# Will this change to a Trainium2 kernel pass its check?

The kernel runs 4 model parts in a row (deberta, vae, musicgen, opt350) on the 8 cores of one Trainium2 chip. It is written with Tile and Bass and kept as a source tree under src/, which a build step joins into one file. The check builds it, runs it in the instruction-level simulator with the race detector on, and compares the outputs with a reference. The source before the change passes.

## The change

~~~diff
--- a/src/deberta/finish.py
+++ b/src/deberta/finish.py
@@ -2,10 +2,10 @@
 from src.common.norm import affine, layer_norm
 from src.common.pe import turn
 from src.deberta import config as c
-def run(kit, work):
+def run(kit):
     nc, par = kit.nc, kit.d_params
     v, vb = kit.kept["d_sum"], kit.kept["d_sumb"]
-    layer_norm(kit, v[:], vb[:], c.EPS, "d_rstd", (0, 1), work)
+    layer_norm(kit, v[:], vb[:], c.EPS, "d_rstd", (0, 1))
     y0T = kit.sb("y0T", [c.KT, c.OWN])
     affine(kit, [y0T], v, par, "g_m", "b_m")
 def by_rows(kit):
--- a/src/deberta/merge.py
+++ b/src/deberta/merge.py
@@ -2,6 +2,7 @@
 from src.common.norm import affine, layer_norm
 from src.common.pe import chain
 from src.deberta import config as c
+from src.musicgen.loads import biases
 def run(kit):
     nc, par = kit.nc, kit.d_params
     send, recv = kit.sb("d_send", [8, c.OWN]), kit.sb("d_recv", [8, c.OWN])
@@ -15,7 +16,7 @@
             kit.stream.hold(last)
         nc.vector.scalar_tensor_tensor(out=v[:, m, :], in0=acc[:], scalar=par.col("b_o", m), in1=own[:, m, :], op0=ALU.add, op1=ALU.add)
         nc.scalar.copy(vb[:, m, :], v[:, m, :])
-    layer_norm(kit, v[:], vb[:], c.EPS, "d_rstd", (4, 5))
+    layer_norm(kit, v[:], vb[:], c.EPS, "d_rstd", (4, 5), biases)
     x1, x1f = kit.sb("d_x1", [c.KT, c.OWN]), kit.sb("d_x1f", [c.KT, c.OWN], F32)
     affine(kit, [x1, x1f], v, par, "g_a", "b_a")
 
--- a/src/musicgen/loads.py
+++ b/src/musicgen/loads.py
@@ -53,5 +53,5 @@
     for w, gain in (("q", "g_a"), ("k", "g_a"), ("v", "g_a"), ("cq", "g_c"), ("up", "g_m")):
         for k in range(c.KT):
             tile = kit.kept[f"m_w{w}"][:, k, :]
-            kit.nc.gpsimd.tensor_scalar(out=tile, in0=tile, scalar1=kit.m_params.col(gain, k), scalar2=None, op0=ALU.mult)
+            kit.nc.vector.tensor_scalar(out=tile, in0=tile, scalar1=kit.m_params.col(gain, k), scalar2=None, op0=ALU.mult)
 
--- a/src/musicgen/plan.py
+++ b/src/musicgen/plan.py
@@ -4,21 +4,21 @@
 PLAN = [
     span("m_rows", 256, "d_tokens", "m_self"),
     span("m_cols", 4 * 48, "d_tokens", "v_attend"),
-    span("m_mask", 512, "d_feed", "m_self"),
-    *(span(f"m_w{n}", HEADS, "d_feed", "m_self") for n in "qkv"),
+    span("m_mask", 512, "d_attend", "m_self"),
+    *(span(f"m_w{n}", HEADS, "d_attend", "m_self") for n in "qkv"),
     span("m_wo", c.KT * ALL, "v_conv1", "m_cross"),
-    span("m_wcq", HEADS, "d_feed", "m_cross"),
-    span("m_wck", 2 * c.MT * 128, "d_feed", "m_self"),
-    span("m_wcv", 2 * c.MT * 128, "d_feed", "m_self"),
-    span("m_mem", 2 * c.MEM, "d_feed", "m_self"),
+    span("m_wcq", HEADS, "d_attend", "m_cross"),
+    span("m_wck", 2 * c.MT * 128, "d_attend", "m_self"),
+    span("m_wcv", 2 * c.MT * 128, "d_attend", "m_self"),
+    span("m_mem", 2 * c.MEM, "d_attend", "m_self"),
     span("m_memT", 2 * c.MEM, "m_self", "m_self"),
     span("m_ckT", 256, "m_self", "m_cross"),
     span("m_cv", 256, "m_self", "m_cross"),
     span("m_wco", c.KT * ALL, "v_conv2", "m_feed"),
-    span("m_wup", 2 * c.KT * c.HID, "d_feed", "m_feed"),
+    span("m_wup", 2 * c.KT * c.HID, "d_attend", "m_feed"),
     span("m_wdn", 2 * 32 * 128, "v_attend", "o_merge"),
-    span("m_b16", 64, "d_finish", "v_conv1"),
-    span("m_bias", 32, "d_finish", "m_feed"),
+    span("m_b16", 64, "d_merge", "d_feed"),
+    span("m_bias", 32, "d_merge", "m_feed"),
     span("m_x", 2 * ALL, "m_self", "o_merge"),
     span("m_xb", ALL, "m_cross", "m_feed"),
     span("m_c", ALL, "m_self", "m_feed"),
--- a/src/schedule.py
+++ b/src/schedule.py
@@ -38,8 +38,7 @@
     for params in (kit.v_params, kit.m_params, kit.o_params):
         params.turn(7)
 def by_hand(kit):
-    d_finish.run(kit, m_loads.biases)
-    m_loads.gains(kit)
+    d_finish.run(kit)
     v_conv.first(kit, v_fold.wait_1, v_fold.normed_1, v_fold.conv_1)
     m_loads.second(kit)
     v_conv.second(kit, v_fold.wait_2, v_fold.normed_2, v_fold.conv_2)
@@ -74,8 +73,8 @@
         kit.tables.ln_exp()
         kit.consts = consts.Consts(kit)
         for step in (
-            d_loads.early, d_tokens.run, d_loads.columns, d_loads.late, late_consts, v_loads.params, m_loads.params, o_loads.params,
-            d_project.run, d_attend.run, d_merge.run, v_loads.weights, m_loads.first, d_feed.run, turn_params,
+            d_loads.early, d_tokens.run, d_loads.columns, d_loads.late, late_consts, v_loads.params, m_loads.params,
+            o_loads.params, d_project.run, m_loads.first, d_attend.run, turn_params, d_merge.run, v_loads.weights, d_feed.run, m_loads.gains,
         ):
             step(kit)
         engine = mybir.EngineType
~~~

## Review

The diff moves m_loads.first ahead of d_attend.run, moves gains onto the vector engine after d_feed.run, and moves biases into d_merge. Starting from the hunk in src/musicgen/loads.py: what do first, second, biases and gains do?

~~~text
$ cat -n src/musicgen/loads.py | sed -n '1,58p'
1	from src.common.kit import ALU, BF16, F32, P
2	from src.common.params import Params
3	from src.common.pe import chain, turn
4	from src.musicgen import config as c
5	def params(kit):
6	    rows = [(n, [(0, kit.ins[f"musicgen_{n}"])], 8) for n in ("g_a", "b_a", "g_c", "b_c", "g_m", "b_m")]
7	    kit.m_params = Params(kit, "m", rows, kit.nc.gpsimd)
8	def matrix(kit, tile, name, kt, n):
9	    w = kit.sb(tile, [kt, n])
10	    kit.stream.load(w, (w[:], kit.ins[name].rearrange("(k p) n -> p k n", p=P)))
11	def first(kit):
12	    mem = kit.sb("m_mem", [c.MEM])
13	    kit.stream.load(mem, (mem[:], kit.ins["musicgen_mem"][:, :]))
14	    for n in ("ck", "cv"):
15	        matrix(kit, f"m_w{n}", f"musicgen_w_{n}", c.MT, 128)
16	    for n in ("q", "k", "v", "cq"):
17	        matrix(kit, f"m_w{n}", f"musicgen_w_{n}", c.KT, 128)
18	    matrix(kit, "m_wup", "musicgen_w_up", c.KT, c.HID)
19	    mask = kit.sb("m_mask", [P], F32)
20	    kit.nc.gpsimd.memset(mask[:], 0.0)
21	    kit.nc.gpsimd.affine_select(out=mask[:], in_=mask[:], pattern=[[-1, P]], compare_op=ALU.is_ge, fill=c.MASKED, base=0, channel_multiplier=1)
22	def second(kit):
23	    matrix(kit, "m_wo", "musicgen_w_o", c.KT, c.D)
24	def third(kit):
25	    matrix(kit, "m_wco", "musicgen_w_co", c.KT, c.D)
26	def fourth(kit):
27	    matrix(kit, "m_wdn", "musicgen_w_down", 32, 128)
28	def source(kit):
29	    nc = kit.nc
30	    mem, memT = kit.kept["m_mem"], kit.sb("m_memT", [c.MT, P])
31	    acc = kit.arena.bank(6, [c.MT, P], BF16, "memT")
32	    for k in range(c.MT):
33	        turn(kit, acc[:, k, :], mem[:, k * P : k * P + P])
34	    nc.scalar.copy(memT[:], acc[:])
35	    keys, values = kit.sb("m_ckT", [P]), kit.sb("m_cv", [P])
36	    acc = kit.arena.bank(7, [2, P], F32, "src")
37	    chain(nc, acc[:, 0, :], [(kit.kept["m_wck"][:, k, :], memT[:, k, :]) for k in range(c.MT)])
38	    chain(nc, acc[:, 1, :], [(memT[:, k, :], kit.kept["m_wcv"][:, k, :]) for k in range(c.MT)])
39	    nc.vector.tensor_copy(keys[:], acc[:, 0, :])
40	    nc.vector.tensor_copy(values[:], acc[:, 1, :])
41	def biases(kit):
42	    nc, par = kit.nc, kit.m_params
43	    b, bias = kit.sb("m_b16", [3, c.KT]), kit.sb("m_bias", [8], F32)
44	    acc = kit.arena.bank(7, [8], F32, "bias")
45	    for i, n in enumerate(("b_a", "b_c", "b_m")):
46	        nc.vector.tensor_copy(b[:, i, :], par.cols_of(n))
47	    for col, (w, at, norm) in enumerate((("q", 0, 0), ("k", 0, 0), ("v", 0, 0), ("cq", 0, 1), *(("up", m * P, 2) for m in range(4)))):
48	        chain(nc, acc[:, col : col + 1], [(kit.kept[f"m_w{w}"][:, k, at : at + P], b[:, norm, k : k + 1]) for k in range(c.KT)])
49	    nc.vector.tensor_copy(bias[:], acc[:])
50	    for col in (0, 3):
51	        nc.vector.tensor_scalar(out=bias[:, col : col + 1], in0=bias[:, col : col + 1], scalar1=0.125, scalar2=None, op0=ALU.mult)
52	def gains(kit):
53	    for w, gain in (("q", "g_a"), ("k", "g_a"), ("v", "g_a"), ("cq", "g_c"), ("up", "g_m")):
54	        for k in range(c.KT):
55	            tile = kit.kept[f"m_w{w}"][:, k, :]
56	            kit.nc.gpsimd.tensor_scalar(out=tile, in0=tile, scalar1=kit.m_params.col(gain, k), scalar2=None, op0=ALU.mult)
~~~

The loads run through kit.stream.load from first, in file lines 11-21; biases takes bank 7 and chains matmuls over the m_w tiles; gains overwrites those tiles in place. Following the src/schedule.py hunk: what surrounds these steps?

~~~text
$ cat -n src/schedule.py | sed -n '1,80p'
1	from contextlib import ExitStack
2	from concourse import mybir
3	from src.common import consts
4	from src.common.arena import Arena
5	from src.common.exchange import Exchange
6	from src.common.kit import Kit
7	from src.common.stream import Stream
8	from src.common.tables import Tables
9	from src.deberta import attend as d_attend
10	from src.deberta import feed as d_feed
11	from src.deberta import finish as d_finish
12	from src.deberta import loads as d_loads
13	from src.deberta import merge as d_merge
14	from src.deberta import plan as d_plan
15	from src.deberta import project as d_project
16	from src.deberta import tokens as d_tokens
17	from src.musicgen import attend as m_attend
18	from src.musicgen import feed as m_feed
19	from src.musicgen import finish as m_finish
20	from src.musicgen import loads as m_loads
21	from src.musicgen import plan as m_plan
22	from src.opt350 import attend as o_attend
23	from src.opt350 import feed as o_feed
24	from src.opt350 import finish as o_finish
25	from src.opt350 import loads as o_loads
26	from src.opt350 import merge as o_merge
27	from src.opt350 import plan as o_plan
28	from src.vae import attend as v_attend
29	from src.vae import conv as v_conv
30	from src.vae import finish as v_finish
31	from src.vae import fold as v_fold
32	from src.vae import loads as v_loads
33	from src.vae import mix as v_mix
34	from src.vae import plan as v_plan
35	def late_consts(kit):
36	    kit.consts.later(kit)
37	def turn_params(kit):
38	    for params in (kit.v_params, kit.m_params, kit.o_params):
39	        params.turn(7)
40	def by_hand(kit):
41	    d_finish.run(kit, m_loads.biases)
42	    m_loads.gains(kit)
43	    v_conv.first(kit, v_fold.wait_1, v_fold.normed_1, v_fold.conv_1)
44	    m_loads.second(kit)
45	    v_conv.second(kit, v_fold.wait_2, v_fold.normed_2, v_fold.conv_2)
46	    m_loads.third(kit)
47	    v_mix.run(kit, v_fold.wait_3, d_finish.by_rows)
48	    d_finish.send(kit)
49	    o_loads.first(kit)
50	    m_loads.fourth(kit)
51	    v_attend.run(kit)
52	    mixes = m_attend.self_attention(kit, own_output, m_loads.source, o_loads.zero_blocks)
53	    mixes = m_attend.cross_attention(kit, mixes, first_cache)
54	    o_loads.second(kit)
55	    m_feed.run(kit, mixes, second_cache)
56	    m_finish.hand_over(kit)
57	    o_attend.run(kit)
58	    o_merge.run(kit, m_feed.rest, m_finish.output)
59	    o_feed.run(kit)
60	    o_finish.run(kit)
61	def own_output(kit):
62	    v_attend.own(kit)
63	    v_finish.run(kit)
64	def first_cache(kit):
65	    o_loads.turn_cache(kit, 0, 12)
66	def second_cache(kit):
67	    o_loads.turn_cache(kit, 12, 24)
68	def run(tc, ins, outs):
69	    with ExitStack() as stack:
70	        kit = Kit(tc, ins, outs)
71	        kit.arena = Arena(tc, stack, consts.PLAN + d_plan.PLAN + v_plan.PLAN + m_plan.PLAN + o_plan.PLAN)
72	        kit.stream, kit.exchange = Stream(kit), Exchange(kit)
73	        kit.tables = Tables(kit)
74	        kit.tables.ln_exp()
75	        kit.consts = consts.Consts(kit)
76	        for step in (
77	            d_loads.early, d_tokens.run, d_loads.columns, d_loads.late, late_consts, v_loads.params, m_loads.params, o_loads.params,
78	            d_project.run, d_attend.run, d_merge.run, v_loads.weights, m_loads.first, d_feed.run, turn_params,
79	        ):
80	            step(kit)
~~~

The first lines showed kit.stream.load, kit.sb, kit.arena.bank and kit.kept as the shared machinery of src/musicgen/loads.py. Where are the stream, the spans and the bank calls used in src?

~~~text
$ grep -rnE 'class |def span|arena\.bank\(|stream\.(load|hold|[a-z_]+)\(|span\("d_|def bank|def sb' src
src/opt350/feed.py:8:    acc = kit.arena.bank(1, [4, 32], F32, "up")
src/opt350/feed.py:13:    acc = kit.arena.bank(2, [c.B], F32, "down")
src/opt350/merge.py:19:    acc = kit.arena.bank(0, [8, c.B], F32, "o")
src/opt350/finish.py:9:    y, rows, acc = kit.sb("y3T", [8, c.B]), kit.sb("y3rows", [c.D]), kit.arena.bank(0, [8, P], BF16, "y3")
src/opt350/loads.py:18:        kit.stream.load(dst, *((dst[:, :, h, :], kit.ins[name][:, h, :, :].rearrange("b s e -> s b e")) for h in (0, 1)))
src/opt350/loads.py:26:        acc = kit.arena.bank(6 + b // 4 % 2, [4, P], BF16, "kT")
src/deberta/tokens.py:9:        acc = kit.arena.bank(i % 4, [c.KT, P], BF16, "xT")
src/deberta/feed.py:9:        acc = kit.arena.bank(m % 4, [c.OWN], F32, "up")
src/deberta/feed.py:15:        acc = kit.arena.bank(4 + m % 4, [c.OWN], F32, "down")
src/deberta/project.py:31:        acc = kit.arena.bank((6, 7, 4)[i // 4], [4, P], F32, "v")
src/deberta/merge.py:12:        acc = kit.arena.bank(m % 4, [c.OWN], F32, "o")
src/deberta/merge.py:15:            kit.stream.hold(last)
src/deberta/plan.py:4:    span("d_rows", 256, "start", "d_finish"),
src/deberta/plan.py:5:    span("d_cols", 4 * 66, "start", "d_finish"),
src/deberta/plan.py:7:    span("d_xT", 2 * c.KT * c.WIDE, "d_tokens", "d_project"),
src/deberta/plan.py:9:    span("d_bqk", 32, "start", "d_project"),
src/deberta/plan.py:10:    span("d_pick", 256, "start", "d_project"),
src/deberta/plan.py:11:    span("d_own", 2 * c.KT * c.OWN, "d_project", "d_finish"),
src/deberta/plan.py:12:    span("d_qT", 2 * c.T, "d_project", "d_project"),
src/deberta/plan.py:13:    span("d_qA", 2 * c.T, "d_tokens", "d_attend"),
src/deberta/plan.py:14:    span("d_qB", 2 * 640, "d_tokens", "d_attend"),
src/deberta/plan.py:15:    span("d_kT", 2 * c.T, "d_project", "d_attend"),
src/deberta/plan.py:16:    span("d_v", 2 * c.T, "d_project", "d_attend"),
src/deberta/plan.py:17:    span("d_skewA", 2 * c.SKEW_A, "start", "d_attend"),
src/deberta/plan.py:18:    span("d_skewB", 2 * c.SKEW_B, "start", "d_attend"),
src/deberta/plan.py:19:    span("d_skewB0", 2 * c.T, "start", "d_attend"),
src/deberta/plan.py:20:    span("d_s", 2 * 4 * c.T, "d_attend", "d_attend"),
src/deberta/plan.py:21:    span("d_p", 2 * 2 * c.T, "d_attend", "d_attend"),
src/deberta/plan.py:22:    span("d_pT", 2 * 2 * c.T, "d_attend", "d_attend"),
src/deberta/plan.py:23:    span("d_top", 192, "d_attend", "d_attend"),
src/deberta/plan.py:24:    span("d_mix", 2 * 15 * 64, "d_attend", "d_attend"),
src/deberta/plan.py:25:    span("d_mixB", 2 * 4 * c.OWN, "d_tokens", "d_attend"),
src/deberta/plan.py:26:    span("d_send", 2 * 8 * c.OWN, "d_tokens", "d_merge"),
src/deberta/plan.py:27:    span("d_recv", 2 * 8 * c.OWN, "start", "d_merge"),
src/deberta/plan.py:28:    span("d_wo", 2 * 8 * c.D, "start", "d_merge"),
src/deberta/plan.py:31:    span("d_sum", 4 * c.KT * c.OWN, "d_merge", "d_finish"),
src/deberta/plan.py:32:    span("d_sumb", 2 * c.KT * c.OWN, "d_merge", "d_finish"),
src/deberta/plan.py:33:    span("d_rstd", 4 * c.OWN, "d_merge", "d_finish"),
src/deberta/plan.py:34:    span("d_x1", 2 * c.KT * c.OWN, "d_merge", "d_feed"),
src/deberta/plan.py:35:    span("d_x1f", 4 * c.KT * c.OWN, "d_merge", "d_feed"),
(96 lines in all)
~~~

The schedule places m_loads.first after v_loads.weights, with turn_params last of the printed steps; banks are taken by kit.arena.bank, with numbers 0-7 shared. Candidate hazards: shared bytes for the widened spans, bank 7, and stream order. How does src/common/arena.py place spans and guard banks?

~~~text
$ cat -n src/common/arena.py | sed -n '1,70p'
1	from concourse import mybir
2	from src.common.kit import P
3	SBUF_BYTES = 207 * 1024
4	BANK = 2048
5	ALIGN = 64
6	def place(entries, capacity=SBUF_BYTES):
7	    offsets, done = {}, []
8	    for name, size, first, last in sorted(entries, key=lambda e: (-e[1] * (e[3] - e[2] + 1), e[0])):
9	        size = -(-size // ALIGN) * ALIGN
10	        at = 0
11	        for o, s in sorted((o, s) for o, s, f, l in done if f <= last and first <= l):
12	            if at + size <= o:
13	                break
14	            at = max(at, o + s)
15	        if at + size > capacity:
16	            raise ValueError(f"arena: {name} ({size} bytes, stages {first} to {last}) ends at {at + size}")
17	        offsets[name] = at
18	        done.append((at, size, first, last))
19	    return offsets
20	class Arena:
21	    def __init__(self, tc, stack, entries):
22	        self.sizes = {e[0]: e[1] for e in entries}
23	        assert len(self.sizes) == len(entries), "arena: a name is planned twice"
24	        self.offsets = place(entries)
25	        self.pool = stack.enter_context(tc.sbuf_pool(name="arena", bufs=1))
26	        self.banks = stack.enter_context(tc.psum_pool(name="banks", bufs=1))
27	        self.serial = 0
28	    def sbuf(self, name, shape, dtype):
29	        base = name if name in self.offsets else name.split("#")[0]
30	        self.serial += 1
31	        return self.at(f"{name}_{self.serial}", shape, dtype, self.offsets[base], self.sizes[base])
32	    def ring(self, name, slot, shape, dtype):
33	        size = mybir.dt.size(dtype) * _count(shape)
34	        size = -(-size // 32) * 32
35	        slots = self.sizes[name] // size
36	        self.serial += 1
37	        return self.at(f"{name}_{self.serial}", shape, dtype, self.offsets[name] + slot % slots * size, size)
38	    def at(self, name, shape, dtype, offset, size):
39	        assert mybir.dt.size(dtype) * _count(shape) <= size, (name, shape, size)
40	        return self.pool.tile([P, *shape], dtype, name=name.replace("#", "_"), offset=offset)
41	    def bank(self, bank, shape, dtype, name="acc"):
42	        self.serial += 1
43	        return self.banks.tile([P, *shape], dtype, name=f"{name}_{self.serial}", offset=bank * BANK)
44	def _count(shape):
45	    n = 1
46	    for x in shape:
47	        n *= x
48	    return n
~~~

The schedule builds Stream(kit), and every m_loads.first load passes through kit.stream.load; src/deberta/merge.py:15 calls kit.stream.hold(last). What queue, semaphore or order does the stream give those loads, and what does hold attach?

~~~text
$ cat -n src/common/stream.py | sed -n '1,60p'
1	from concourse import mybir
2	from src.common.order import order, wait
3	RING = 24
4	class Stream:
5	    def __init__(self, kit):
6	        self.kit, self.nc, self.tc = kit, kit.nc, kit.tc
7	        self.sems = [kit.tc.alloc_semaphore(f"load{i}") for i in range(RING)]
8	        self.count, self.previous, self.gate = 0, None, None
9	    def hold(self, ins):
10	        self.gate = ins
11	    def load(self, tile, *parts):
12	        sem = self.sems[self.count % RING]
13	        self.count += 1
14	        with self.tc.tile_critical(done={(sem, 16 * len(parts)): [tile[:]]}, name="load") as section:
15	            for dst, src in parts:
16	                self.nc.sync.dma_start(out=dst, in_=src).then_inc(sem, 16)
17	        if self.previous is not None:
18	            order(self.kit, section, self.previous)
19	        if self.gate is not None:
20	            wait(self.kit, section, self.gate.ins)
21	            self.gate = None
22	        self.previous = section
~~~

The arena places greedily by bytes times stages and refuses past 207 KiB; the stream chains every load on the sync queue, with 24 semaphores cycled. Open hazards: capacity at d_attend, bytes taken from tiles ending at d_project, semaphore reuse, gated order, bank 7. Which spans in src/vae/plan.py start early enough to share bytes with the m_ spans?

~~~text
$ grep -rnE 'span\("[vmocki]|span\("d_[wf]|STAGES|def span|span\(f|span\("[^d]|"(start|d_tokens|d_project)", *"' src/vae/plan.py
5:    span("v_rows", 256, "d_tokens", "v_attend"),
6:    span("v_cols", 4 * 52, "d_tokens", "v_attend"),
7:    span("v_w1", c.TAPS * W, "d_feed", "v_conv1"),
8:    span("v_w2", c.TAPS * W, "d_feed", "v_conv2"),
9:    *(span(f"v_w{n}", W, "d_feed", "v_conv2") for n in "qkvo"),
10:    *(span(f"v_w{n}T", W, "v_conv1", "v_conv2") for n in "qkv"),
11:    span("v_wqk", W, "v_conv1", "v_attend"),
12:    span("v_wvo", W, "v_conv1", "v_attend"),
13:    span("v_bias", 32, "v_conv1", "v_conv2"),
14:    span("v_vec", 64, "v_conv1", "m_self"),
15:    span("v_u", 32, "v_conv1", "v_attend"),
16:    span("v_stat", 4 * 4 * 6, "v_conv1", "v_mix"),
17:    span("v_mv", 4 * 4 * 2, "v_conv1", "v_mix"),
18:    span("v_pay", 4 * 8, "v_conv1", "v_mix"),
19:    span("v_all", 4 * 64, "d_merge", "v_mix"),
20:    span("v_norm", 4 * 64, "v_conv1", "v_mix"),
21:    span("v_b1", 32, "v_conv1", "v_conv1"),
22:    span("v_total", 32, "v_conv1", "v_mix"),
23:    span("v_h", 2 * 4 * 132, "v_conv1", "v_conv2"),
24:    span("v_y", 4 * 4 * 130, "v_conv1", "v_conv2"),
25:    span("v_x2", 4 * c.C, "v_conv2", "m_self"),
26:    span("v_x2b", 2 * c.C, "v_conv2", "v_mix"),
27:    span("v_x2all", 8 * 2 * c.C, "d_feed", "v_attend"),
28:    span("v_hT", 8 * 2 * c.C, "v_mix", "v_attend"),
29:    span("v_hq", 4 * c.C, "v_mix", "v_attend"),
30:    span("v_hr", 8 * 2 * c.C, "v_mix", "v_attend"),
31:    span("v_qk", 4 * c.C, "v_attend", "v_attend"),
32:    span("v_row", 512, "v_attend", "v_attend"),
33:    span("v_small0", 32, "v_attend", "v_attend"),
34:    span("v_small1", 32, "v_attend", "v_attend"),
35:    span("v_p0", 2 * c.N, "v_attend", "v_attend"),
36:    span("v_p1", 2 * c.N, "v_attend", "v_attend"),
37:    span("v_pT", 4 * c.N, "v_attend", "v_attend"),
38:    span("v_ph", 4 * c.C, "v_attend", "v_attend"),
39:    span("y1T", 2 * c.C, "m_self", "m_self"),
40:    span("y1odd", 2 * c.C, "v_attend", "m_self"),
41:    span("y1in", 2 * 7 * c.C, "m_self", "m_cross"),
42:    span("y1rows", 2 * c.C, "m_self", "m_cross"),
~~~

The arena sorts entries by size times stage count, so sizes in bytes and stage counts decide; the deberta spans printed use c.T, c.WIDE, c.OWN, c.KT and c.D. Which lines of deberta read or allocate the tiles that end at d_project, and on which engine, so that loads issued before d_attend.run may take their bytes?

~~~text
$ grep -rnE 'd_xT|d_w|d_bqk|d_pick|d_qT|d_kT|"d_v"|^(T|WIDE|OWN|KT|D|SKEW_A|SKEW_B|HID|[A-Z_]+) *=|^    (\*\()?span\(f|d_q[AB]' src/deberta
src/deberta/tokens.py:5:    xT, evac = kit.sb("d_xT", [c.KT, c.WIDE]), Evac(kit, "v")
src/deberta/tokens.py:14:    qA, qB = kit.sb("d_qA", [c.T]), kit.sb("d_qB", [640])
src/deberta/config.py:3:BLOCKS = HID // 512
src/deberta/config.py:4:HEAD = 256
src/deberta/config.py:6:OWN = OWN_HEAD + EDGE + 128 + EDGE
src/deberta/config.py:7:MAIN = slice(OWN_HEAD + EDGE, OWN - EDGE)
src/deberta/config.py:8:WIDE = T + EDGE
src/deberta/config.py:9:EPS = 1e-5
src/deberta/config.py:10:SKEW_A = T + 9 * 128
src/deberta/config.py:11:SKEW_B = T + 3 * 128
src/deberta/feed.py:10:        chain(nc, acc[:], [(kit.kept[f"d_wup#{m // 4}"][:, k, m % 4 * P : m % 4 * P + P], x1[:, k, :]) for k in range(c.KT)])
src/deberta/feed.py:16:        chain(nc, acc[:], [(kit.kept[f"d_wdn#{k // 4}"][:, k % 4, m * P : m * P + P], hid[:, k, :]) for k in range(c.HT)])
src/deberta/project.py:6:CHUNKS = ((0, 512), (512, 512), (1024, 256))
src/deberta/project.py:9:    xT, kT, qT = kit.kept["d_xT"], kit.sb("d_kT", [c.T]), kit.sb("d_qT", [c.T])
src/deberta/project.py:10:    qA, bias = kit.kept["d_qA"], kit.kept["d_bqk"]
src/deberta/project.py:13:        chain(nc, acc[:, :n], [(kit.kept["d_wk"][:, k, :], xT[:, k, at : at + n]) for k in range(c.KT)])
src/deberta/project.py:17:        chain(nc, acc[:, :n], [(kit.kept["d_wq"][:, k, :], xT[:, k, at : at + n]) for k in range(c.KT)])
src/deberta/project.py:27:    v, evac = kit.sb("d_v", [c.TILES, P]), Evac(kit, "av")
src/deberta/project.py:28:    bias = (kit.kept["d_pick"][:2, :], kit.kept["d_rows"][:2, :])
src/deberta/project.py:33:            chain(kit.nc, acc[:, j, :], [(xT[:, k, (i + j) * P : (i + j + 1) * P], kit.kept["d_wv"][:, k, :]) for k in range(c.KT)] + [bias])
src/deberta/project.py:39:    nc, qB, rows = kit.nc, kit.kept["d_qB"], B
src/deberta/merge.py:9:    wo, own = kit.sb("d_wo", [8, c.D]), kit.sb("d_own", [c.KT, c.OWN])
src/deberta/plan.py:3:PLAN = [
src/deberta/plan.py:6:    *(span(f"d_x#{i}", 4 * c.D, "start", "d_tokens") for i in range(c.PAIRS)),
src/deberta/plan.py:7:    span("d_xT", 2 * c.KT * c.WIDE, "d_tokens", "d_project"),
src/deberta/plan.py:8:    *(span(f"d_w{n}", 2 * c.KT * 128, "start", "d_project") for n in "kqv"),
src/deberta/plan.py:9:    span("d_bqk", 32, "start", "d_project"),
src/deberta/plan.py:10:    span("d_pick", 256, "start", "d_project"),
src/deberta/plan.py:12:    span("d_qT", 2 * c.T, "d_project", "d_project"),
src/deberta/plan.py:13:    span("d_qA", 2 * c.T, "d_tokens", "d_attend"),
src/deberta/plan.py:14:    span("d_qB", 2 * 640, "d_tokens", "d_attend"),
src/deberta/plan.py:15:    span("d_kT", 2 * c.T, "d_project", "d_attend"),
src/deberta/plan.py:16:    span("d_v", 2 * c.T, "d_project", "d_attend"),
src/deberta/plan.py:28:    span("d_wo", 2 * 8 * c.D, "start", "d_merge"),
src/deberta/plan.py:29:    *(span(f"d_wup#{i}", 2 * c.KT * 512, "start", "d_feed") for i in range(c.BLOCKS)),
src/deberta/plan.py:30:    *(span(f"d_wdn#{i}", 2 * 4 * c.D, "start", "d_feed") for i in range(c.BLOCKS)),
src/deberta/loads.py:26:    both, pick = kit.sb("d_bqk", [3], F32), kit.sb("d_pick", [P])
src/deberta/loads.py:37:    w, src = kit.sb(f"d_w{name}", [c.KT, P]), kit.ins[f"deberta_w_{name}"].rearrange("(k p) n -> p k n", p=P)
src/deberta/loads.py:44:    ins, wo = kit.ins, kit.sb("d_wo", [8, c.D])
src/deberta/loads.py:50:        up = kit.sb(f"d_wup#{i}", [c.KT, 512])
(49 lines in all)
~~~

Deberta shows d_xT, d_wk, d_wq and d_wv read by matmul chains in src/deberta/project.py:13-33; with d_bqk, d_pick and d_qT these are the tiles ending at d_project that m_ loads may replace, and the vae spans before d_feed are small. Where does src issue semaphore operations, critical sections, gates and ordering calls that bind those loads, the exchange and by_hand?

~~~text
$ grep -rnE 'tile_critical|wait_ge|then_inc|order\(|hold\(|def (wait|order)|by_hand|dma_start|remote|no_sync|add_dep|exchange\.' src
src/opt350/feed.py:12:    kit.exchange.gather(every[:], hid[:], "R p j i -> S p R j i")
src/opt350/feed.py:17:    kit.exchange.gather(kit.kept["o_v"][:], own[:], "R p i -> S p R i")
src/opt350/merge.py:16:    kit.exchange.gather(every[:], kit.kept["o_mix"][:], "R p i -> S p R i")
src/opt350/finish.py:14:    nc.sync.dma_start(out=kit.outs[3][:, :], in_=rows[: c.B, :])
src/deberta/merge.py:8:    kit.exchange.scatter(recv[:], send[:], "R p S i -> S p R i")
src/deberta/merge.py:15:            kit.stream.hold(last)
src/deberta/finish.py:21:    kit.exchange.to_first("y0", [
src/musicgen/feed.py:33:    kit.exchange.gather(every[:], hid[:], "R p j i -> S p R j i", stream=stream)
src/musicgen/finish.py:7:    kit.exchange.gather(every[:], part[:], "R p i -> S p R i")
src/musicgen/finish.py:12:    kit.exchange.to_first("y2", [(rows[:], kit.sb("y2in", [7, P])[:], kit.outs[2].rearrange("t (r c) -> r t c", r=8))])
src/musicgen/attend.py:52:    kit.exchange.gather(every[:], mix[:], "R p i -> S p R i")
src/musicgen/attend.py:64:                kit.stream.hold(last)
src/vae/mix.py:10:    kit.exchange.gather_all([(every[: c.GROUPS], pay[: c.GROUPS], "R p c i -> S p R c i"), (xall[:], x2b[:], "R p c i -> S p c R i")])
src/vae/mix.py:21:    kit.stream.hold(last)
src/vae/conv.py:6:    kit.exchange.gather(every[: c.GROUPS], pay[: c.GROUPS], "R p c i -> S p R c i")
src/vae/fold.py:37:def wait_1(kit):
src/vae/fold.py:45:def wait_2(kit):
src/vae/fold.py:54:def wait_3(kit):
src/vae/finish.py:9:    kit.exchange.to_first("y1", [(rows[:], kit.sb("y1in", [7, c.C])[:], kit.outs[1].rearrange("(r p) c -> r p c", r=8))])
src/vae/group.py:21:    kit.stream.hold(last)
src/schedule.py:40:def by_hand(kit):
src/schedule.py:83:            by_hand(kit)
src/common/params.py:10:                queue.dma_start(out=self.stack[at : at + n, col : col + width], in_=src.rearrange("(r c) -> r c", c=width))
src/common/stream.py:9:    def hold(self, ins):
src/common/stream.py:14:        with self.tc.tile_critical(done={(sem, 16 * len(parts)): [tile[:]]}, name="load") as section:
src/common/stream.py:16:                self.nc.sync.dma_start(out=dst, in_=src).then_inc(sem, 16)
src/common/stream.py:18:            order(self.kit, section, self.previous)
src/common/tables.py:9:            order(self.kit, self.load.ins, after.ins)
src/common/tables.py:11:        order(self.kit, ins.ins, self.load.ins)
src/common/order.py:4:def order(kit, later, earlier):
src/common/order.py:6:def wait(kit, later, earlier):
src/common/consts.py:31:        nc.gpsimd.dma_start(out=self.place[:], in_=table[ds(kit.pid.load("pool"), 1), :, :].rearrange("c p k -> (c p) k"))
src/common/exchange.py:23:            count = sum(cc.remote_dma_broadcast_einops(d, s, remote_sem=arrived, **how) for d, s, how in sends)
src/common/exchange.py:36:                        cc.remote_dma(box[:, rank - 1, :], rows, remote_sem=arrived, pid=to.peer_pid,
src/common/exchange.py:43:                        kit.nc.sync.dma_start(out=out[1:, :, :].rearrange("r p c -> p r c"), in_=box)
src/common/exchange.py:45:            kit.nc.sync.dma_start(out=out[0, :, :], in_=rows)
src/common/pipeline.py:30:        with tc.tile_critical(done=done, name=self.name) as section:
src/common/pipeline.py:35:                        getattr(nc, op.engine).wait_ge(sems[f], need)
src/common/pipeline.py:39:                    ins.then_inc(sems[op.engine], 1)
~~~

The grep for the vae plan shows v_all and v_x2all beginning at d_merge and d_feed, and the deberta lines show the project matmuls. The change runs m_loads.first right after d_project.run. What in src/deberta/project.py touches d_xT, d_qA, d_qB and d_own to the last line, and on which engines?

~~~text
$ cat -n src/deberta/project.py | sed -n '1,70p'
1	from concourse import bass
2	from src.common.kit import ACT, ALU, F32, P, ds
3	from src.common.pe import Evac, chain
4	from src.deberta import config as c
5	A, B = slice(0, 64), slice(64, 128)
6	CHUNKS = ((0, 512), (512, 512), (1024, 256))
7	def run(kit):
8	    nc, bank = kit.nc, kit.arena.bank
9	    xT, kT, qT = kit.kept["d_xT"], kit.sb("d_kT", [c.T]), kit.sb("d_qT", [c.T])
10	    qA, bias = kit.kept["d_qA"], kit.kept["d_bqk"]
11	    for i, (at, n) in enumerate(CHUNKS):
12	        acc = bank(4 + i, [512], F32, "k")
13	        chain(nc, acc[:, :n], [(kit.kept["d_wk"][:, k, :], xT[:, k, at : at + n]) for k in range(c.KT)])
14	        nc.scalar.activation(out=kT[:, at : at + n], in_=acc[:, :n], func=ACT.Identity, bias=bias[:, 1:2])
15	    for i, (at, n) in enumerate(CHUNKS):
16	        acc = bank((7, 4, 5)[i], [512], F32, "q")
17	        chain(nc, acc[:, :n], [(kit.kept["d_wq"][:, k, :], xT[:, k, at : at + n]) for k in range(c.KT)])
18	        tiles = lambda t, rows: t[rows, at : at + n].rearrange("p (t i) -> p t i", i=P)
19	        nc.vector.tensor_scalar(out=tiles(qA, A), in0=backwards(acc[A, :n]), scalar1=bias[A, 0:1], scalar2=0.125, op0=ALU.add, op1=ALU.mult)
20	        nc.scalar.activation(out=tiles(qT, B), in_=backwards(acc[B, :n]), func=ACT.Identity, bias=bias[B, 2:3], scale=0.125)
21	    values(kit, xT)
22	    pick_half(kit, qT)
23	    own = kit.sb("d_own", [c.KT, c.OWN])
24	    nc.vector.tensor_copy(own[:, :, : c.OWN_HEAD], xT[:, :, ds(kit.pid.load("dve") * 32, 32)])
25	    nc.vector.tensor_copy(own[:, :, c.OWN_HEAD :], xT[:, :, ds(kit.pid.load("dve") * 128 + c.HEAD - c.EDGE, 128 + 2 * c.EDGE)])
26	def values(kit, xT):
27	    v, evac = kit.sb("d_v", [c.TILES, P]), Evac(kit, "av")
28	    bias = (kit.kept["d_pick"][:2, :], kit.kept["d_rows"][:2, :])
29	    for i in range(0, c.TILES, 4):
30	        n = min(4, c.TILES - i)
31	        acc = kit.arena.bank((6, 7, 4)[i // 4], [4, P], F32, "v")
32	        for j in range(n):
33	            chain(kit.nc, acc[:, j, :], [(xT[:, k, (i + j) * P : (i + j + 1) * P], kit.kept["d_wv"][:, k, :]) for k in range(c.KT)] + [bias])
34	        evac.copy(v[:, i : i + n, :], acc[:, :n, :])
35	def backwards(ap):
36	    (part, (step, n)) = ap.ap
37	    return bass.AP(ap.tensor, ap.offset + (P - 1) * step, [part, [P * step, n // P], [-step, P]])
38	def pick_half(kit, qT):
39	    nc, qB, rows = kit.nc, kit.kept["d_qB"], B
40	    f0, f1 = kit.consts.flag(0, rows), kit.consts.flag(1, rows)
41	    for out, a, b in ((qB[rows, 0:128], 0, 128), (qB[rows, 128:640], 256, 768)):
42	        n = out.shape[-1]
43	        nc.vector.tensor_scalar(out=out, in0=qT[rows, a : a + n], scalar1=f0, scalar2=None, op0=ALU.mult)
44	        nc.vector.scalar_tensor_tensor(out=out, in0=qT[rows, b : b + n], scalar=f1, in1=out, op0=ALU.mult, op1=ALU.add)
~~~

The d_xT readers in src/deberta/project.py:13, 17 and 33 are PE chains, and lines 24-25 read it on vector, all before the step ends; d_qT feeds pick_half on vector at 38-44. One open hazard is reuse of the 24 load semaphores of src/common/stream.py:12. How many stream loads does src/deberta/loads.py, seen in the earlier grep, issue before m_loads.first, and of which tiles?

~~~text
$ cat -n src/deberta/loads.py | sed -n '1,60p'
1	from concourse import bass
2	from src.common.consts import HALF0, HALF1, PICK
3	from src.common.kit import ALU, F32, P, ds
4	from src.common.params import Params
5	from src.deberta import config as c
6	def early(kit):
7	    tokens(kit)
8	    s = kit.pid.load("sp") % 2
9	    for name in "kqv":
10	        heads(kit, name, s)
11	    skew(kit, "d_skewB0", c.T, 1, 1152 - s * 128)
12	    skew(kit, "d_skewB", c.SKEW_B, 1, 512 - s * 512)
13	    skew(kit, "d_skewA", c.SKEW_A, s * 2, 0)
14	    vectors(kit)
15	def vectors(kit):
16	    nc, ins, rows = kit.nc, kit.ins, []
17	    for name in ("vx", "vy", "qx", "kx", "qy", "ky"):
18	        b = ins[f"deberta_b_{name[0]}"]
19	        rows.append((name, [(0, b[0:128])] if name[1] == "x" else [(0, b[128:192]), (64, b[64:128])], 1))
20	    rows += [(n, [(0, ins[f"deberta_{n}"])], r) for n, r in
21	             (("b_o", 6), ("g_a", 6), ("b_a", 6), ("b_up", 24), ("b_down", 6), ("g_m", 6), ("b_m", 6))]
22	    kit.d_params = Params(kit, "d", rows, nc.scalar)
23	def columns(kit):
24	    nc, par = kit.nc, kit.d_params
25	    par.turn(7)
26	    both, pick = kit.sb("d_bqk", [3], F32), kit.sb("d_pick", [P])
27	    x, y = par.cols[:, 2:4], par.cols[:, 4:6]
28	    nc.vector.tensor_scalar(out=both[:, 0:2], in0=x, scalar1=kit.consts.flag(HALF0), scalar2=None, op0=ALU.mult)
29	    nc.vector.scalar_tensor_tensor(out=both[:, 0:2], in0=y, scalar=kit.consts.flag(HALF1), in1=both[:, 0:2], op0=ALU.mult, op1=ALU.add)
30	    nc.vector.tensor_scalar(out=both[:, 2:3], in0=both[:, 0:1], scalar1=0.125, scalar2=None, op0=ALU.mult)
31	    nc.vector.tensor_copy(pick[:2, :], kit.consts.flag(PICK, slice(0, 2)).to_broadcast([2, P]))
32	def tokens(kit):
33	    for i in range(c.PAIRS):
34	        t = kit.sb(f"d_x#{i}", [2, c.D])
35	        kit.stream.load(t, (t[:], kit.ins["deberta_x"][256 * i : 256 * i + 256, :].rearrange("(j p) n -> p j n", p=P)))
36	def heads(kit, name, s):
37	    w, src = kit.sb(f"d_w{name}", [c.KT, P]), kit.ins[f"deberta_w_{name}"].rearrange("(k p) n -> p k n", p=P)
38	    kit.stream.load(w, (w[:, :, 0:64], src[:, :, ds(s * 128, 64)]), (w[:, :, 64:128], src[:, :, 64:128]))
39	def skew(kit, name, width, row, first):
40	    dst = kit.sb(name, [width])
41	    src = kit.ins["deberta_pos_bias"][ds(row, 1), ds(first, width)]
42	    kit.stream.load(dst, (dst[:], bass.AP(src.tensor, src.offset, [[1, P], [1, width]])))
43	def late(kit):
44	    ins, wo = kit.ins, kit.sb("d_wo", [8, c.D])
45	    src, parts = ins["deberta_w_o"].rearrange("(m h e) n -> e m h n", h=3, e=64), []
46	    for h, rows, at in ((0, slice(0, 64), 0), (2, slice(0, 64), 1), (1, slice(64, 128), 0), (1, slice(64, 128), 1)):
47	        parts.append((wo[rows, at::2, :], src[:, :, h, :]))
48	    kit.stream.load(wo, *parts)
49	    for i in range(c.BLOCKS):
50	        up = kit.sb(f"d_wup#{i}", [c.KT, 512])
51	        kit.stream.load(up, (up[:], ins["deberta_w_up"][:, 512 * i : 512 * i + 512].rearrange("(k p) n -> p k n", p=P)))
52	    for i in range(c.BLOCKS):
53	        down = kit.sb(f"d_wdn#{i}", [4, c.D])
54	        kit.stream.load(down, (down[:], ins["deberta_w_down"][512 * i : 512 * i + 512, :].rearrange("(k p) n -> p k n", p=P)))
~~~

There are five token loads if c.PAIRS is 5 (likely, 1280 rows over 256), three head, three skew and one plus 2*c.BLOCKS late loads; with c.BLOCKS 6 (b_down has 6 rows, b_up 24) that is 24, so m_mem likely meets the semaphore of d_x#0. Does the library or documentation order a second critical section's increments on a reused semaphore after the waits for the first?

~~~text
$ grep -rnE 'semaphore race|sem(aphore)?s?.{0,60}(reus|same queue|in order|two increments|different increments)|done.{0,60}(sem|wait|section|critical)|(reus|earlier|previous).{0,50}semaphore' docs
(library or docs, not printed)
~~~

Yes: docs/trainium-docs/programming-models/02-tile.md:147 and 157 say, for sections with done=, that counts run from the section's entry and that an increment on a listed semaphore waits for the previous section's count (line 174 excepts increments from other cores), which answers reuse of load semaphores. Still open is capacity at d_attend, from the hunk in src/musicgen/plan.py. What sizes do the configs give, and which remaining spans are live there?

~~~text
$ grep -rnE '^(T|D|C|N|KT|MT|MEM|HID|HEADS|ALL|W|TAPS|PAIRS|EDGE|OWN_HEAD|SBUF|[A-Z, ]+) += |STAGES|^def span|span\(f?"[^dvmy][a-z_{}0-9]*", .*"(start|d_[a-z]+)", "' src
src/opt350/config.py:1:B, D, KT, S, HID, PAIRS = 24, 1024, 8, 128, 512, 64
src/opt350/config.py:2:EPS = 1e-5
src/opt350/plan.py:3:HEADS = 2 * c.KT * 128
src/opt350/plan.py:4:PLAN = [
src/opt350/plan.py:5:    span("o_rows", 256, "d_tokens", "o_finish"),
src/opt350/plan.py:6:    span("o_cols", 4 * 48, "d_tokens", "o_finish"),
src/opt350/attend.py:5:HEADS = (slice(0, 64), slice(64, 128))
src/deberta/config.py:1:T, D, KT, HID, HT, E = 1280, 768, 6, 3072, 24, 64
src/deberta/config.py:2:TILES, PAIRS = T // 128, T // 256
src/deberta/config.py:3:BLOCKS = HID // 512
src/deberta/config.py:4:HEAD = 256
src/deberta/config.py:6:OWN = OWN_HEAD + EDGE + 128 + EDGE
src/deberta/config.py:7:MAIN = slice(OWN_HEAD + EDGE, OWN - EDGE)
src/deberta/config.py:8:WIDE = T + EDGE
src/deberta/config.py:9:EPS = 1e-5
src/deberta/project.py:5:A, B = slice(0, 64), slice(64, 128)
src/deberta/project.py:6:CHUNKS = ((0, 512), (512, 512), (1024, 256))
src/deberta/plan.py:3:PLAN = [
src/deberta/attend.py:4:BIG = 3.0e38
src/deberta/attend.py:5:PARTS = (((0, 512), (512, 512), (1024, 256)), ((256, 512), (768, 512), (0, 256)))
src/deberta/attend.py:6:A, B = slice(0, 64), slice(64, 128)
src/musicgen/config.py:1:T, D, KT, MEM, MT, HID = 128, 1024, 8, 768, 6, 512
src/musicgen/config.py:2:EPS = 1e-5
src/musicgen/config.py:3:MASKED = -(2.0 ** 100)
src/musicgen/config.py:4:LAST, REST = slice(104, 128), slice(0, 104)
src/musicgen/plan.py:3:HEADS, ALL = 2 * c.KT * 128, 2 * c.D
src/musicgen/plan.py:4:PLAN = [
src/musicgen/attend.py:5:HEADS = (slice(0, 64), slice(64, 128))
src/vae/config.py:1:N, C, CT, TAPS = 1024, 512, 4, 3
src/vae/config.py:2:EPS = 1e-6
src/vae/config.py:3:SCALE = 0.044194174
src/vae/config.py:4:SHARE = 16 * 8
src/vae/config.py:5:GROUPS = 8
src/vae/config.py:6:ODD = slice(1, 256, 2)
src/vae/config.py:7:FIRST = slice(34, 162)
src/vae/config.py:8:WIDE = slice(32, 164)
src/vae/plan.py:3:W = 2 * c.CT * c.C
src/vae/plan.py:4:PLAN = [
src/vae/fold.py:4:BANKS = (5, 6, 7, 5)
src/vae/fold.py:5:PARTS = {"v_wqk": ("v_wqT", "v_wkT"), "v_wvo": ("v_wvT", "v_wo")}
(71 lines in all)
~~~

The configs give musicgen KT 8, MT 6, MEM 768, HID 512 and deberta T 1280, D 768, HID 3072, PAIRS 5, BLOCKS 6; the opt350 spans shown are o_rows and o_cols, both small. Capacity is judged from a sum, not by replaying the greedy placement, so fragmentation remains open. Does the changed kernel pass when the check runs it?

## Verdict

1. The change issues m_loads.first before d_attend.run, calls biases inside d_merge.run, and runs gains on vector after d_feed.run. The spans of the tiles that m_loads.first allocates begin at d_attend instead of d_feed.
2. Bytes: src/common/arena.py:11 separates spans with overlapping stages. The m_ loads may take bytes of tiles ending at d_project, such as d_xT. Their readers (src/deberta/project.py:11-33 and, for d_qT, 43-44) stand earlier in program order; Tile likely orders the overlap.
3. Semaphores: 5 + 3 + 3 + 1 + 12 = 24 stream loads stand ahead, so m_mem reuses load0 of d_x#0. 02-tile.md:147 and 157 count from each section's entry and hold an increment for the previous count. This hazard is closed.
4. Gate: src/deberta/merge.py:15 holds the next load, v_loads.weights before and after. The m_ loads no longer stand behind that gate, so biases does not wait on it. No cycle was seen.
5. Values: src/musicgen/loads.py:45-49 needs turned parameters and unscaled weights. turn_params precedes d_merge.run; gains follows it. This hazard is closed.
6. Bank 7: src/musicgen/loads.py:44 takes it during merge, whose chains use banks 0-3 and whose norm uses 4 and 5; d_feed takes it later. Guarding by Tile is likely.
7. Capacity, which weighs most: m_ additions at d_attend are 8192 + 3072 + 1536 + 8192 + 512 = 21504 bytes. Greedy fragmentation was not replayed and src/deberta/attend.py was not opened; both stay open. Passing is likely.

Forecast: passes.

## The check

~~~text
tile_stack_deberta_vae_musicgen_opt350.py: 46 modules, 1609 lines
Relative error of output 0 in the simulator: 2.747e-03
Relative error of output 1 in the simulator: 3.805e-03
Relative error of output 2 in the simulator: 5.024e-03
Relative error of output 3 in the simulator: 9.510e-03
1 passed
~~~

## What the pass rests on

The changed kernel passed, with relative errors 2.747e-03, 3.805e-03, 5.024e-03 and 9.510e-03. The change placed turn_params before d_merge.run, and biases there calls par.cols_of and chains. How does src/common/params.py, seen in the semaphore grep, create cols?

~~~text
$ cat -n src/common/params.py | sed -n '1,45p'
1	from src.common.kit import BF16, F32, P
2	class Params:
3	    def __init__(self, kit, layer, rows, queue):
4	        self.kit, self.layer, self.at, self.total = kit, layer, {}, sum(n for _, _, n in rows)
5	        assert self.total <= P
6	        self.stack, at = kit.sb(f"{layer}_rows", [P]), 0
7	        for name, parts, n in rows:
8	            for col, src in parts:
9	                width = src.shape[-1] if n == 1 else P
10	                queue.dma_start(out=self.stack[at : at + n, col : col + width], in_=src.rearrange("(r c) -> r c", c=width))
11	            self.at[name] = (at, n)
12	            at += n
13	    def turn(self, bank):
14	        nc, n = self.kit.nc, self.total
15	        flat = self.kit.arena.bank(bank, [P], BF16, "params")
16	        nc.tensor.transpose(flat[:, :n], self.stack[:n, :], self.kit.consts.ident[:n, :n])
17	        self.cols = self.kit.sb(f"{self.layer}_cols", [n], F32)
18	        nc.vector.tensor_copy(self.cols[:], flat[:, :n])
19	    def col(self, name, i=0, rows=slice(0, P)):
20	        at, n = self.at[name]
21	        assert i < n
22	        return self.cols[rows, at + i : at + i + 1]
23	    def cols_of(self, name):
24	        at, n = self.at[name]
25	        return self.cols[:, at : at + n]
~~~

In src/musicgen/plan.py the spans of the tiles of m_loads.first now begin at d_attend, and src/common/arena.py:11 separates only overlapping stages. Where do kit.sb and kit.kept create and look up the tiles?

~~~text
$ grep -rnE 'def sb|kept|def span|"d_attend"|ORDER|index\(' src/common
src/common/stages.py:1:ORDER = (
src/common/stages.py:2:    "start", "d_tokens", "d_project", "d_attend", "d_merge", "d_feed", "d_finish",
src/common/stages.py:6:INDEX = {name: i for i, name in enumerate(ORDER)}
src/common/stages.py:7:def span(name, size, first, last):
src/common/kit.py:22:        self.kept = {}
src/common/kit.py:23:    def sb(self, name, shape, dtype=BF16):
src/common/kit.py:24:        if name not in self.kept:
src/common/kit.py:25:            self.kept[name] = self.arena.sbuf(name, shape, dtype)
src/common/kit.py:26:        return self.kept[name]
src/common/kit.py:28:        self.kept[name] = self.arena.sbuf(name, shape, dtype)
src/common/kit.py:29:        return self.kept[name]
src/common/arena.py:28:    def sbuf(self, name, shape, dtype):
src/common/consts.py:7:    span("flip", 256, "start", "d_attend"),
~~~

The changed spans rest on the stage at which each tile is first allocated, and src/deberta/attend.py was left unread. What tiles does d_attend.run allocate after m_loads.first?

~~~text
$ cat -n src/deberta/attend.py | sed -n '1,60p'
1	from src.common.kit import ACT, ALU, BF16, F32, P
2	from src.common.pipeline import ACTE, DVE, PE, Pipeline
3	from src.deberta import config as c
4	BIG = 3.0e38
5	PARTS = (((0, 512), (512, 512), (1024, 256)), ((256, 512), (768, 512), (0, 256)))
6	A, B = slice(0, 64), slice(64, 128)
7	ON_DVE = (0, 2, 4, 6)
8	def jobs():
9	    a = lambda i: (A, "d_qA", i, "d_skewA", 1152 - 128 * i)
10	    b = lambda k: (B, "d_qB", k, "d_skewB" if k else "d_skewB0", 384 - 128 * (k - 1) if k else 0)
11	    return [b(0), b(1), b(2)], [b(3), b(4)], [a(0), a(1), a(2), a(3)], [a(4), a(5), a(6), a(7)], [a(8), a(9)]
12	def run(kit):
13	    nc, bank, kept = kit.nc, kit.arena.bank, kit.kept
14	    send, mixB = kit.kept["d_send"], kit.kept["d_mixB"]
15	    t = dict(
16	        score=bank(0, [2 * c.T], F32, "score"), turned=[bank(5, [5, P], BF16, "pT"), bank(6, [5, P], BF16, "pT")], acc=bank(7, [4, P], F32, "mix"),
17	        s=[kit.arena.ring("d_s", i, [c.T], F32) for i in (0, 1)], p=[kit.arena.ring("d_p", i, [c.T], BF16) for i in (0, 1)],
18	        pT=[kit.arena.ring("d_pT", i, [c.TILES, P], BF16) for i in (0, 1)], top=kit.sb("d_top", [3, 16], F32), mix=kit.sb("d_mix", [15, 64]),
19	    )
20	    Attention(kit, t).emit()
21	    targets(kit, t["mix"])
22	    halves(kit, send, mixB)
23	def targets(kit, mix):
24	    nc, send, mixB = kit.nc, kit.kept["d_send"], kit.kept["d_mixB"]
25	    for n, (rows, dst, jobs_, bank) in enumerate(((B, mixB, range(0, 5), 0), (A, send, range(5, 11), 1), (A, send, range(11, 15), 3))):
26	        acc = kit.arena.bank(bank, [len(jobs_), P], BF16, "mixT")
27	        for j, i in enumerate(jobs_):
28	            nc.tensor.transpose(acc[rows, j, :], mix[:, i, :], kit.consts.flip[:])
29	        heads = (1, 2, 0)[n]
30	        copy = nc.scalar.copy if n == 1 else nc.vector.tensor_copy
31	        for k in range(heads):
32	            copy(dst[rows, 4 * k : 4 * k + 4, : c.OWN_HEAD], acc[rows, k, :].rearrange("p (s i) -> p s i", s=4))
33	        at = 4 if n == 2 else 0
34	        copy(dst[rows, at : at + 4, c.MAIN], acc[rows, heads:, :])
35	def halves(kit, send, mixB):
36	    nc = kit.nc
37	    for half in (0, 1):
38	        nc.vector.tensor_scalar(out=send[B, 4 * half : 4 * half + 4, :], in0=mixB[B, :, :], scalar1=kit.consts.flag(half, B), scalar2=None, op0=ALU.mult)
39	    low, high, end = c.OWN_HEAD, c.OWN - c.EDGE, c.OWN
40	    nc.vector.tensor_copy(send[:, 1:8, low : low + c.EDGE], send[:, 0:7, high - c.EDGE : high])
41	    nc.vector.tensor_copy(send[:, 0:7, high:end], send[:, 1:8, low + c.EDGE : low + 2 * c.EDGE])
42	class Attention:
43	    def __init__(self, kit, tiles):
44	        self.kit, self.nc, self.t, self.line = kit, kit.nc, tiles, Pipeline(kit, "attend")
45	        self.jobs, self.groups = [], []
46	        for g, members in enumerate(jobs()):
47	            self.groups.append((len(self.jobs), len(members)))
48	            self.jobs += [(g, slot, *m) for slot, m in enumerate(members)]
49	        n = len(self.jobs)
50	        self.main, self.shared, self.max, self.exp, self.value, self.out = ([None] * n for _ in range(6))
51	        self.turn, self.empty = [[None, None] for _ in range(n)], [[None, None] for _ in range(n)]
52	    def emit(self):
53	        n = len(self.jobs)
54	        self.scores(0)
55	        self.scores_shared(0)
56	        for i in range(n + 3):
57	            if i < n:
58	                self.maximum(i)
59	            if 0 <= i - 3:
60	                self.group_end(i - 3)
~~~

kit.sb allocates a name once, src/common/arena.py:11 keeps bytes apart by stage, and src/deberta/attend.py:15-19 takes d_s, d_p, d_pT, d_top and d_mix after m_loads.first. If the span of m_wup kept its old start at d_feed, where would the greedy order put it beside the opt350 spans listed in src/opt350/plan.py?

~~~text
$ cat -n src/opt350/plan.py | sed -n '1,45p'
1	from src.common.stages import span
2	from src.opt350 import config as c
3	HEADS = 2 * c.KT * 128
4	PLAN = [
5	    span("o_rows", 256, "d_tokens", "o_finish"),
6	    span("o_cols", 4 * 48, "d_tokens", "o_finish"),
7	    span("o_wq", HEADS, "v_attend", "o_attend"),
8	    span("o_wk", HEADS, "v_attend", "o_attend"),
9	    span("o_wv", HEADS, "v_attend", "o_attend"),
10	    span("o_kraw", 2 * c.B * 128, "v_attend", "m_cross"),
11	    span("o_kT", 2 * c.B * 129, "m_self", "o_attend"),
12	    span("o_vpast", 2 * c.B * 128, "v_attend", "o_attend"),
13	    span("o_wo", 2 * c.KT * c.D, "v_attend", "o_merge"),
14	    span("o_wup", 2 * c.KT * c.HID, "m_cross", "o_feed"),
15	    span("o_wdn", 2 * 32 * 128, "m_cross", "o_feed"),
16	    span("o_qb", 2 * c.B * c.PAIRS, "m_self", "o_attend"),
17	    span("o_dup", 2 * c.KT * c.PAIRS, "o_attend", "o_attend"),
18	    span("o_vnew", 256, "o_attend", "o_attend"),
19	    span("o_p", 2 * 160, "o_attend", "o_attend"),
20	    span("o_small", 32, "o_attend", "o_attend"),
21	    span("o_pT", 128, "o_attend", "o_attend"),
22	    span("o_diag", 128, "o_attend", "o_attend"),
23	    span("o_mix", 64, "o_attend", "o_merge"),
24	    span("o_all", 2 * 8 * c.B, "m_feed", "o_merge"),
25	    span("o_v", 4 * 8 * c.B, "m_feed", "o_finish"),
26	    span("o_vb", 2 * 8 * c.B, "o_merge", "o_finish"),
27	    span("o_x1", 2 * 8 * c.B, "o_merge", "o_feed"),
28	    span("o_x1f", 4 * 8 * c.B, "o_merge", "o_feed"),
29	    span("o_hid", 2 * 4 * c.B, "o_feed", "o_feed"),
30	    span("o_hidall", 2 * 32 * c.B, "m_feed", "o_feed"),
31	    span("o_own", 4 * c.B, "o_feed", "o_feed"),
32	    span("y3T", 2 * 8 * c.B, "o_finish", "o_finish"),
33	    span("y3rows", 2 * c.D, "o_finish", "o_finish"),
34	    span("o_rstd", 4 * c.B, "o_merge", "o_finish"),
35	]
~~~

The greedy order depends on the number of stages between a span's first and last names; src/common/stages.py:1-6 was printed only in part. Which stages stand after d_finish, and how many does a span from d_feed or d_attend to m_self or m_feed cover?

~~~text
$ cat -n src/common/stages.py | sed -n '1,12p'
1	ORDER = (
2	    "start", "d_tokens", "d_project", "d_attend", "d_merge", "d_feed", "d_finish",
3	    "v_conv1", "v_conv2", "v_mix", "v_attend",
4	    "m_self", "m_cross", "m_feed", "o_attend", "o_merge", "o_feed", "o_finish", "end",
5	)
6	INDEX = {name: i for i, name in enumerate(ORDER)}
7	def span(name, size, first, last):
8	    return (name, size, INDEX[first], INDEX[last])
~~~

src/common/stages.py puts d_attend at 3 and d_feed at 5. In score order m_wco, m_wo and o_wo take three times 16384 bytes, so m_wup lies at 49152. With a start at d_feed, d_skewA likely lands after d_xT, from at least 46080 for 4864 bytes, across 49152. Does the kernel fail when the span of m_wup starts at d_feed again?

The start stage d_attend in the span of m_wup keeps its bytes apart from tiles still live in d_attend.run. m_loads.first now allocates m_wup before that step. With d_feed as start, src/common/arena.py:11 no longer separates m_wup from d_skewA, which was allocated earlier and is read afterwards. The load of m_wup should then need the release of d_skewA, while later attention instructions still use d_skewA, so Tile's scheduler likely stops at the build.

~~~diff
--- a/src/musicgen/plan.py
+++ b/src/musicgen/plan.py
@@ -15,7 +15,7 @@
     span("m_ckT", 256, "m_self", "m_cross"),
     span("m_cv", 256, "m_self", "m_cross"),
     span("m_wco", c.KT * ALL, "v_conv2", "m_feed"),
-    span("m_wup", 2 * c.KT * c.HID, "d_attend", "m_feed"),
+    span("m_wup", 2 * c.KT * c.HID, "d_feed", "m_feed"),
     span("m_wdn", 2 * 32 * 128, "v_attend", "o_merge"),
     span("m_b16", 64, "d_merge", "d_feed"),
     span("m_bias", 32, "d_merge", "m_feed"),
~~~

Likely a deadlock at the build: Tile's scheduler should report instructions or tile slots waiting on each other, because m_wup takes bytes of d_skewA before d_attend.run has read them.

~~~text
tile_stack_deberta_vae_musicgen_opt350.py: 46 modules, 1609 lines
E   concourse.bass_interp.DeadlockException: Deadlock detected!
E   Tile v_w1_115_1380 (needed by I-4286, InstRemoteWaitInc from src/common/stream.py:14) is waiting for a slot of tag 'offset=0 bytes=12288 bufs=1 align_bytes=32' of pool 'arena' (bufs=1); all of that tag's slots are held by d_wo_39_290.
E   Tile o_kraw_223_2617 (needed by I-4341, InstRemoteWaitInc from src/common/stream.py:14) is waiting for a slot of tag 'offset=105472 bytes=6144 bufs=1 align_bytes=32' of pool 'arena' (bufs=1); live tiles on the bytes of that tag's free slots: d_wup_3_43_313, d_wup_4_44_318.
E   Tile m_wup_75_572 (needed by I-4253, InstRemoteWaitInc from src/common/stream.py:14) is waiting for a slot of tag 'offset=49152 bytes=8192 bufs=1 align_bytes=32' of pool 'arena' (bufs=1); live tiles on the bytes of that tag's free slots: d_skewA_18_168, d_skewB_17_163, flip_2_102.
E   Tile v_wv_119_1404 (needed by I-4306, InstRemoteWaitInc from src/common/stream.py:14) is waiting for a slot of tag 'offset=139264 bytes=4096 bufs=1 align_bytes=32' of pool 'arena' (bufs=1); live tiles on the bytes of that tag's free slots: d_v_63_451.
E   Tile params_92_1186 (needed by I-1187, InstMatmult from src/common/params.py:16) is waiting for a slot of tag 'offset=14336 bytes=2048 bufs=1 align_bytes=32' of pool 'banks' (bufs=1); all of that tag's slots are held by mix_80_585.
E   Tile v_wq_117_1394 (needed by I-4296, InstRemoteWaitInc from src/common/stream.py:14) is waiting for a slot of tag 'offset=135168 bytes=4096 bufs=1 align_bytes=32' of pool 'arena' (bufs=1); live tiles on the bytes of that tag's free slots: d_pT_85_590, d_pT_86_591, d_v_63_451.
E   Tile v_wo_120_1409 (needed by I-4311, InstRemoteWaitInc from src/common/stream.py:14) is waiting for a slot of tag 'offset=131072 bytes=4096 bufs=1 align_bytes=32' of pool 'arena' (bufs=1); live tiles on the bytes of that tag's free slots: d_kT_55_398, d_pT_85_590.
E   Tile v_w2_116_1387 (needed by I-4291, InstRemoteWaitInc from src/common/stream.py:14) is waiting for a slot of tag 'offset=32768 bytes=12288 bufs=1 align_bytes=32' of pool 'arena' (bufs=1); live tiles on the bytes of that tag's free slots: d_p_83_588, d_p_84_589, d_s_81_586, d_s_82_587.
E   Tile v_wk_118_1399 (needed by I-4301, InstRemoteWaitInc from src/common/stream.py:14) is waiting for a slot of tag 'offset=45056 bytes=4096 bufs=1 align_bytes=32' of pool 'arena' (bufs=1); live tiles on the bytes of that tag's free slots: d_p_84_589, d_skewA_18_168.
E   If the tiles on a line above must be live at the same time, raise bufs= for their tag or give some of them another tag.
E   If tiles on the same bytes must be live at the same time, give one of them other bytes, for example with offset= or a larger ring window.
Core 0 deadlocked waiting for tile slot v_w1_115_1380 (space=SB, bytes=1572864, tag=Some("offset=0 bytes=12288 bufs=1 align_bytes=32_arena_95")) in I-4286
Core 0 deadlocked waiting for tile slot o_kraw_223_2617 (space=SB, bytes=786432, tag=Some("offset=105472 bytes=6144 bufs=1 align_bytes=32_arena_95")) in I-4341
Core 0 deadlocked waiting for tile slot m_wup_75_572 (space=SB, bytes=1048576, tag=Some("offset=49152 bytes=8192 bufs=1 align_bytes=32_arena_95")) in I-4253
Core 0 deadlocked waiting for tile slot v_wv_119_1404 (space=SB, bytes=524288, tag=Some("offset=139264 bytes=4096 bufs=1 align_bytes=32_arena_95")) in I-4306
Core 0 deadlocked waiting for tile slot params_92_1186 (space=PSUM, bytes=262144, tag=Some("offset=14336 bytes=2048 bufs=1 align_bytes=32_banks_98")) in I-1187
Core 0 deadlocked waiting for tile slot v_wq_117_1394 (space=SB, bytes=524288, tag=Some("offset=135168 bytes=4096 bufs=1 align_bytes=32_arena_95")) in I-4296
Core 0 deadlocked waiting for tile slot v_wo_120_1409 (space=SB, bytes=524288, tag=Some("offset=131072 bytes=4096 bufs=1 align_bytes=32_arena_95")) in I-4311
Core 0 deadlocked waiting for tile slot v_w2_116_1387 (space=SB, bytes=1572864, tag=Some("offset=32768 bytes=12288 bufs=1 align_bytes=32_arena_95")) in I-4291
Core 0 deadlocked waiting for tile slot v_wk_118_1399 (space=SB, bytes=524288, tag=Some("offset=45056 bytes=4096 bufs=1 align_bytes=32_arena_95")) in I-4301
(cores stuck: [0]; every core's waits and its program are in check.log)
1 failed
~~~

## Why

In the changed kernel, src/schedule.py runs m_loads.first directly before d_attend.run, and the span of m_wup starts at d_attend, so src/common/arena.py:11 keeps it off the bytes of tiles planned through that stage, such as d_skewA and d_skewB. With only that start moved back to d_feed, Tile's scheduler deadlocked at the build: m_wup waited for its slot at offset 49152 while d_skewA, d_skewB and flip, which src/deberta/attend.py names at lines 9, 10 and 28, were live on its bytes. The printed messages do not show what held the attention back, and the runs do not isolate the other moved spans, turn_params, biases or gains. In these runs, m_wup held where its span started at the stage of the deberta step following its load, and failed where its load preceded d_attend.run but its span started at d_feed.

Read before the verdict: src/musicgen/loads.py:1-58, src/schedule.py:1-80, src/common/arena.py:1-70, src/common/stream.py:1-60, src/deberta/project.py:1-70, src/deberta/loads.py:1-60.
